# Will this change to a Trainium2 kernel pass its check?

The kernel runs 3 model parts in a row (aimv2, helium, llama1b) on the 8 cores of one Trainium2 chip. It is written with Tile and Bass and kept as a source tree under src/, which a build step joins into one file. The check builds it, runs it in the instruction-level simulator with the race detector on, and compares the outputs with a reference. The source before the change passes.

## The change

~~~diff
--- a/src/order.py
+++ b/src/order.py
@@ -1,5 +1,5 @@
 ORDER = [
-    ("columns", 0), ("load", 23, False), ("columns", 1), ("a.residual",), ("zero", 0), ("zero", 1), ("zero", 2),
+    ("columns", 0), ("load", 8, False), ("columns", 1), ("load", 15, False), ("a.residual",), ("zero", 0), ("zero", 1), ("zero", 2),
     ("warm", 8, 7), ("g.turn", 0), ("a.squares", 0), ("a.squares", 1), ("a.squares", 2), ("a.squares", 3),
     ("warm", 2, 7), ("a.root", 0), ("a.scale", 0), ("a.root", 1), ("a.turn", 0), ("warm", 7, 7), ("a.scale", 1),
     ("a.root", 2), ("a.scale", 2), ("a.turn", 1), ("warm", 1, 7), ("a.root", 3), ("a.scale", 3), ("a.turn", 2),
~~~

## Review

The change splits the entry load 23 in ORDER of src/order.py into load 8 and load 15, with columns 1 between them. What does the whole order list hold, and where do further load entries stand?

~~~text
$ cat -n src/order.py | sed -n '1,80p'
1	ORDER = [
2	    ("columns", 0), ("load", 23, False), ("columns", 1), ("a.residual",), ("zero", 0), ("zero", 1), ("zero", 2),
3	    ("warm", 8, 7), ("g.turn", 0), ("a.squares", 0), ("a.squares", 1), ("a.squares", 2), ("a.squares", 3),
4	    ("warm", 2, 7), ("a.root", 0), ("a.scale", 0), ("a.root", 1), ("a.turn", 0), ("warm", 7, 7), ("a.scale", 1),
5	    ("a.root", 2), ("a.scale", 2), ("a.turn", 1), ("warm", 1, 7), ("a.root", 3), ("a.scale", 3), ("a.turn", 2),
6	    ("warm", 2, 7), ("a.turn", 3), ("warm", 2, 7), ("a.query_key", 1, 0), ("a.query_key", 0, 0),
7	    ("a.query_key", 1, 1), ("a.scores", 1), ("a.query_key", 0, 1), ("a.values", 0), ("a.norm", 1), ("a.values", 1),
8	    ("a.turn_p", 1, "dve"), ("a.scores", 2), ("zero", 3), ("open",), ("a.mix", 1), ("a.scores", 3), ("a.norm", 2),
9	    ("a.turn_p", 2, "dve"), ("a.scores", 0), ("a.mix", 2), ("a.norm", 3), ("a.turn_p", 3, "act"), ("a.norm", 0),
10	    ("a.mix", 3), ("a.turn_p", 0, "dve"), ("a.mix", 0), ("g.turn", 1), ("consts",), ("h.fold", 0), ("h.fold", 1),
11	    ("h.fold", 2), ("warm", 14, 3), ("core",), ("a.project", 1), ("a.sums_x1", 1), ("a.project", 3), ("a.project", 2),
12	    ("a.sums_x1", 3), ("a.sums_x1", 2), ("h.fold", 3), ("h.fold", 4), ("h.fold", 5), ("a.gate", 1), ("load", 1),
13	    ("load", 1), ("a.root_x1", 1), ("a.up", 1), ("load", 1), ("a.activate", 1), ("a.root_x1", 2), ("a.finish", 1),
14	    ("h.fold", 6), ("load", 3), ("load", 1), ("a.gate", 2), ("load", 1), ("a.root_x1", 3), ("a.up", 2), ("load", 1),
15	    ("a.activate", 2), ("a.turn_hid", 1), ("a.gate", 3), ("a.finish", 2), ("h.fold", 7), ("a.down", 1),
16	    ("a.turn_hid", 2), ("a.up", 3), ("a.activate", 3), ("a.finish", 3), ("a.down", 2), ("a.turn_hid", 3),
17	    ("l.turn_keys", 1, "dve"), ("a.down", 3), ("a.fold", 1), ("l.turn_keys", 0, "dve"), ("l.turn_keys", 5, "act"),
18	    ("a.sums_y", 1), ("a.project", 0), ("l.turn_keys", 6, "act"), ("a.fold", 2), ("a.sums_x1", 0), ("a.sums_y", 2),
19	    ("l.turn_keys", 2, "dve"), ("l.turn_keys", 3, "act"), ("a.fold", 3), ("h.root", 0), ("a.rows", 1, "act"),
20	    ("a.sums_y", 3), ("load", 3), ("h.multiply", 0), ("h.root", 1), ("h.rotate", 0), ("h.multiply", 1), ("load", 3),
21	    ("h.turn", 0), ("a.rows", 3, "act"), ("h.rotate", 1), ("h.scores", 0, 1), ("h.scores", 0, 0), ("load", 1),
22	    ("h.multiply", 2), ("h.norm", 0, 1), ("h.turn", 1), ("h.norm", 0, 0), ("h.root", 2), ("h.turn_p", 0, 1, "act"),
23	    ("h.turn_p", 0, 0, "dve"), ("h.scores", 1, 0), ("load", 1), ("l.turn_keys", 4, "dve"), ("h.mix", 0),
24	    ("h.send_mix", 0), ("a.root_x1", 0), ("a.gate", 0), ("h.rotate", 2), ("a.activate", 0), ("a.up", 0),
25	    ("h.turn", 2), ("h.scores", 1, 1), ("a.finish", 0), ("h.norm", 1, 0), ("a.rows", 2, "act"), ("l.collect",),
26	    ("h.norm", 1, 1), ("h.turn_p", 1, 0, "dve"), ("load", 1), ("a.turn_hid", 0), ("load", 2), ("h.scores", 2, 0),
27	    ("h.project", 0), ("h.norm", 2, 0), ("load", 1), ("h.turn_p", 1, 1, "act"), ("l.prepare",), ("h.scores", 2, 1),
28	    ("a.down", 0), ("h.norm", 2, 1), ("l.root",), ("h.turn_p", 2, 1, "act"), ("h.turn_p", 2, 0, "act"), ("h.mix", 1),
29	    ("l.multiply",), ("h.send_mix", 1), ("l.scale",), ("h.send", 0), ("h.mix", 2), ("l.rotate",),
30	    ("l.turn_keys", 7, "act"), ("load", 1), ("l.spread",), ("a.fold", 0), ("h.send_mix", 2), ("l.score",),
31	    ("l.softmax",), ("h.project", 1), ("load", 1), ("l.turn",), ("h.write", 0), ("l.own",), ("h.send", 1), ("l.mix",),
32	    ("h.project", 2), ("h.send", 2), ("h.write", 1), ("h.write", 2), ("l.project",), ("a.rows", 0, "act"),
33	    ("warm", 4, 7), ("l.add_up",),
34	]
~~~

The diff names the entries load and columns of ORDER in src/order.py. Which lines of src/ handle these entries, and which functions do they call?

~~~text
$ grep -rnE 'ORDER|"load"|"columns"|def load|def columns|columns\(' src
src/main.py:3:from src.order import ORDER
src/main.py:21:        arena = Arena(tc, stack, BUFFERS, ORDER)
src/main.py:25:        schedule.run(kit, ORDER)
src/aimv2/norm_in.py:19:    gain = columns(kit, "aimv2_g_a").unsqueeze(2).to_broadcast([P, KD, P])
src/common/arena.py:31:def loading(first, end, order):
src/common/arena.py:34:        if step[0] == "load":
src/common/stream.py:10:    def load(self, count, gated=True):
src/common/columns.py:13:def load(kit, group):
src/common/columns.py:35:def columns(kit, name):
src/common/columns.py:44:    return columns(kit, name)[:, 0:1]
src/order.py:1:ORDER = [
src/order.py:2:    ("columns", 0), ("load", 23, False), ("columns", 1), ("a.residual",), ("zero", 0), ("zero", 1), ("zero", 2),
src/order.py:12:    ("a.sums_x1", 3), ("a.sums_x1", 2), ("h.fold", 3), ("h.fold", 4), ("h.fold", 5), ("a.gate", 1), ("load", 1),
src/order.py:13:    ("load", 1), ("a.root_x1", 1), ("a.up", 1), ("load", 1), ("a.activate", 1), ("a.root_x1", 2), ("a.finish", 1),
src/order.py:14:    ("h.fold", 6), ("load", 3), ("load", 1), ("a.gate", 2), ("load", 1), ("a.root_x1", 3), ("a.up", 2), ("load", 1),
src/order.py:20:    ("a.sums_y", 3), ("load", 3), ("h.multiply", 0), ("h.root", 1), ("h.rotate", 0), ("h.multiply", 1), ("load", 3),
src/order.py:21:    ("h.turn", 0), ("a.rows", 3, "act"), ("h.rotate", 1), ("h.scores", 0, 1), ("h.scores", 0, 0), ("load", 1),
src/order.py:23:    ("h.turn_p", 0, 0, "dve"), ("h.scores", 1, 0), ("load", 1), ("l.turn_keys", 4, "dve"), ("h.mix", 0),
src/order.py:26:    ("h.norm", 1, 1), ("h.turn_p", 1, 0, "dve"), ("load", 1), ("a.turn_hid", 0), ("load", 2), ("h.scores", 2, 0),
src/order.py:27:    ("h.project", 0), ("h.norm", 2, 0), ("load", 1), ("h.turn_p", 1, 1, "act"), ("l.prepare",), ("h.scores", 2, 1),
src/order.py:30:    ("l.turn_keys", 7, "act"), ("load", 1), ("l.spread",), ("a.fold", 0), ("h.send_mix", 2), ("l.score",),
src/order.py:31:    ("l.softmax",), ("h.project", 1), ("load", 1), ("l.turn",), ("h.write", 0), ("l.own",), ("h.send", 1), ("l.mix",),
src/steps.py:36:    "load": lambda kit, *args: kit.stream.load(*args),
src/steps.py:37:    "columns": columns.load,
src/chunks.py:13:def loads(name):
src/build.py:158:def load(name):
~~~

The grep showed that load goes to kit.stream.load in src/common/stream.py and columns to columns.load in src/common/columns.py, and that src/common/arena.py also reads the load steps. How does stream.load place and order its transfers?

~~~text
$ cat -n src/common/stream.py | sed -n '1,80p'
1	from src.common.order import wait_for
2	RING = 8
3	FIRST = 8
4	SHORT = 512
5	class Stream:
6	    def __init__(self, kit, lists):
7	        self.kit, self.issued = kit, 0
8	        self.ring = [kit.tc.alloc_semaphore(f"stream{i}") for i in range(RING)]
9	        self.chunks = (chunk for each in lists for chunk in each(kit))
10	    def load(self, count, gated=True):
11	        tc, nc = self.kit.tc, self.kit.nc
12	        for _ in range(count):
13	            chunk = next(self.chunks)
14	            landed = self.ring[self.issued % RING]
15	            cap = {} if self.issued < FIRST else {"max_dma_last_dim": SHORT}
16	            self.issued += 1
17	            done = {(landed, 16 * len(chunk)): [self.kit.arena.tile_of(chunk[0][0])[:]]}
18	            with tc.tile_critical(name=f"load{self.issued}", done=done) as section:
19	                for out, in_ in chunk:
20	                    nc.sync.dma_start(out, in_, **cap).then_inc(landed, 16)
21	            if gated and self.kit.last_matmul is not None:
22	                wait_for(tc, section, self.kit.last_matmul)
23	    def finish(self):
24	        assert next(self.chunks, None) is None, "the order leaves loads out"
~~~

The order list showed load 23 before columns 1, with gated False on that entry. How does the arena in src/common/arena.py use the load steps and the positions of steps to place memory?

~~~text
$ cat -n src/common/arena.py | sed -n '1,80p'
1	from typing import NamedTuple
2	from src.common.dims import BANK, P, PSUM, SIZE
3	LIMIT = 190 * 1024
4	START, END = "start", "end"
5	class Buffer(NamedTuple):
6	    name: str
7	    shape: tuple
8	    dtype: object
9	    born: str
10	    dies: str
11	    count: int = 1
12	    rows: int = P
13	    shared: bool = False
14	    @property
15	    def bytes(self):
16	        n = SIZE[self.dtype]
17	        for d in self.shape:
18	            n *= d
19	        return -(-n // 32) * 32
20	    def life(self, index, order):
21	        def places(steps):
22	            if steps in (START, END):
23	                return [-1 if steps == START else len(order)]
24	            if steps.startswith("load:"):
25	                return loading(*map(int, steps.split(":")[1:]), order)
26	            every = self.count == 1 or self.shared
27	            mine = [i for i, s in enumerate(order) if s[0] in steps.split() and (every or s[1] == index)]
28	            assert mine, f"{self.name}: no step {steps} {index}"
29	            return mine
30	        return min(places(self.born)), max(places(self.dies))
31	def loading(first, end, order):
32	    places, done = [], 0
33	    for i, step in enumerate(order):
34	        if step[0] == "load":
35	            if done < end and done + step[1] > first:
36	                places.append(i)
37	            done += step[1]
38	    return places
39	def lay_out(buffers, order):
40	    placed, offsets = [], {}
41	    todo = [(b, i, *b.life(i, order)) for b in buffers for i in range(b.count)]
42	    todo.sort(key=lambda x: (x[2] - x[3], -x[0].bytes))
43	    for b, i, lo, hi in todo:
44	        assert lo <= hi, (b.name, i)
45	        start = 0
46	        for s, e in sorted((s, e) for s, e, l, h in placed if l <= hi and lo <= h):
47	            if start + b.bytes <= s:
48	                break
49	            start = max(start, e)
50	        placed.append((start, start + b.bytes, lo, hi))
51	        offsets[b.name, i] = start
52	    return offsets, max(e for _, e, _, _ in placed)
53	class Arena:
54	    def __init__(self, tc, stack, buffers, order):
55	        names = [b.name for b in buffers]
56	        assert len(set(names)) == len(names), "two buffers share a name"
57	        self.buffers = {b.name: b for b in buffers}
58	        self.offsets, top = lay_out(buffers, order)
59	        assert top <= LIMIT, f"the plan needs {top} bytes of SBUF"
60	        self.sbuf = stack.enter_context(tc.tile_pool(name="arena", bufs=1))
61	        self.psum = stack.enter_context(tc.tile_pool(name="banks", bufs=1, space=PSUM))
62	        self.tiles, self.turn = {}, {}
63	    def __call__(self, name, index=0):
64	        if (name, index) not in self.tiles:
65	            b = self.buffers[name]
66	            assert index < b.count, (name, index)
67	            label = name.replace(".", "_") + f"_{index}"
68	            self.tiles[name, index] = self.sbuf.tile([b.rows, *b.shape], b.dtype, name=label, offset=self.offsets[name, index])
69	        return self.tiles[name, index]
70	    def all_of(self, name):
71	        return [self(name, i) for i in range(self.buffers[name].count)]
72	    def tile_of(self, view):
73	        return next(t for t in self.tiles.values() if t[:].tensor.name == view.tensor.name)
74	    def bank(self, ring, shape, dtype):
75	        turn = self.turn[ring] = self.turn.get(ring, -1) + 1
76	        index = ring[turn % len(ring)]
77	        return self.psum.tile(list(shape), dtype, name=f"bank{index}", offset=index * BANK)
~~~

The grep put load at line 13 and columns at line 35 of src/common/columns.py. Which tiles, queue and semaphores does columns.load use for groups 0 and 1?

~~~text
$ cat -n src/common/columns.py | sed -n '1,60p'
1	from src.common.arena import END, START, Buffer
2	from src.common.dims import BF16, F32, P
3	GROUPS = (
4	    (("aimv2_g_a", 8),),
5	    (("aimv2_g_m", 1), ("llama1b_cos", 1), ("llama1b_sin", 1)),
6	)
7	SPREAD_GAINS = ("helium_g_a", "llama1b_g_a")
8	TOTALS = [sum(n for _, n in group) for group in GROUPS]
9	BUFFERS = [Buffer(f"g.rows{i}", (P,), BF16, START, "g.turn", rows=n) for i, n in enumerate(TOTALS)]
10	BUFFERS += [Buffer(f"g.columns{i}", (n,), F32, "g.turn", END) for i, n in enumerate(TOTALS)]
11	BUFFERS += [Buffer(f"g.{name}.bf16", (2, 8), BF16, START, "g.turn") for name in SPREAD_GAINS]
12	BUFFERS += [Buffer(f"g.{name}", (2, 8), F32, "g.turn", END) for name in SPREAD_GAINS]
13	def load(kit, group):
14	    rows, at, queue = kit.arena(f"g.rows{group}"), 0, kit.nc.sync
15	    for name, n in GROUPS[group]:
16	        values = kit.ins[name]
17	        if len(values.shape) == 1:
18	            queue.dma_start(rows[at : at + n, :], values[:].rearrange("(k p) -> k p", p=P))
19	        else:
20	            width = values.shape[1]
21	            many = values[0:1, :].unsqueeze(1).to_broadcast([1, P // width, width])
22	            queue.dma_start(rows[at : at + 1, :].rearrange("o (r w) -> o r w", w=width), many)
23	        at += n
24	    if group:
25	        for name in SPREAD_GAINS:
26	            queue.dma_start(kit.arena(f"g.{name}.bf16")[:], kit.ins[name][:].rearrange("(m p k) -> p m k", p=P, m=2))
27	def turn(kit, group, ring):
28	    n = TOTALS[group]
29	    bank = kit.arena.bank(ring, [P, n], BF16)
30	    kit.nc.tensor.transpose(bank[:], kit.arena(f"g.rows{group}")[:], kit.const.eye[:n, :n])
31	    kit.nc.vector.tensor_copy(kit.arena(f"g.columns{group}")[:], bank[:])
32	    if group:
33	        for name in SPREAD_GAINS:
34	            kit.nc.vector.tensor_copy(kit.arena(f"g.{name}")[:], kit.arena(f"g.{name}.bf16")[:])
35	def columns(kit, name):
36	    for i, group in enumerate(GROUPS):
37	        at = 0
38	        for other, n in group:
39	            if other == name:
40	                return kit.arena(f"g.columns{i}")[:, at : at + n]
41	            at += n
42	    raise KeyError(name)
43	def column(kit, name):
44	    return columns(kit, name)[:, 0:1]
~~~

The grep showed def loads at line 13 of src/chunks.py. Which chunks make up the stream, and in which order?

~~~text
$ cat -n src/chunks.py | sed -n '1,80p'
1	CHUNKS = (
2	    ("a.tokens", 4),
3	    ("a.projections", 3),
4	    ("a.output", 1),
5	    ("a.hidden", 7),
6	    ("h.projections", 9),
7	    ("h.output", 4),
8	    ("l.keys", 4),
9	    ("l.projections", 6),
10	    ("l.values", 4),
11	    ("l.output", 4),
12	)
13	def loads(name):
14	    at = 0
15	    for other, n in CHUNKS:
16	        if other == name:
17	            return f"load:{at}:{at + n}"
18	        at += n
19	    raise KeyError(name)
~~~

The grep showed arena and schedule.run in src/main.py at lines 21 and 25. What is set up before the first step of ORDER?

~~~text
$ cat -n src/main.py | sed -n '1,60p'
1	from contextlib import ExitStack
2	from src import schedule
3	from src.order import ORDER
4	from src.steps import LOADS
5	from src.aimv2 import config as a_config
6	from src.aimv2 import plan as a_plan
7	from src.common import columns, consts, warm
8	from src.common.arena import Arena
9	from src.common.kit import Kit
10	from src.common.pipeline import Pipelines
11	from src.common.stream import Stream
12	from src.helium import config as h_config
13	from src.helium import plan as h_plan
14	from src.llama1b import config as l_config
15	from src.llama1b import plan as l_plan
16	BUFFERS = consts.BUFFERS + warm.BUFFERS + columns.BUFFERS + a_plan.BUFFERS + h_plan.BUFFERS + l_plan.BUFFERS
17	def input_shard_spec():
18	    return {**a_config.SHARDS, **h_config.SHARDS, **l_config.SHARDS}
19	def tile_stack_aimv2_helium_llama1b_kernel(tc, ins, outs):
20	    with ExitStack() as stack:
21	        arena = Arena(tc, stack, BUFFERS, ORDER)
22	        kit = Kit(tc, tc.nc, ins, outs, arena, stack)
23	        kit.const = consts.Consts(kit)
24	        kit.stream, kit.pipelines = Stream(kit, LOADS), Pipelines(kit)
25	        schedule.run(kit, ORDER)
~~~

The lines read so far show three openings: the sort of lay_out uses step indices, so offsets may move; the eight ring semaphores serve chunk n and chunk n+8; and the sync queue order changes. Which buffers does src/aimv2/plan.py declare, with which births, deaths and sizes?

~~~text
$ cat -n src/aimv2/plan.py | sed -n '1,80p'
1	from src.aimv2.config import HC, KD, KH, T, TILES
2	from src.common.arena import END, START, Buffer
3	from src.common.dims import BF16, CORES, F32, P
4	RECEIVED = [
5	    Buffer("a.mix_all", (KD, P), BF16, START, "a.project", TILES),
6	    Buffer("a.x1_all", (KD, P), BF16, START, "a.gate a.up", TILES),
7	    Buffer("a.x1_sums", (2 * P,), BF16, START, "a.root_x1", TILES, rows=CORES),
8	    Buffer("a.part_all", (CORES, P), BF16, START, "a.fold", TILES),
9	    Buffer("a.y_all", (KD, P), BF16, START, END, TILES),
10	    Buffer("a.y_sums", (2 * P,), BF16, START, END, TILES, rows=CORES),
11	]
12	BUFFERS = RECEIVED + [
13	    Buffer("a.x", (KD * P,), BF16, START, "a.scale", TILES),
14	    Buffer("a.xr", (TILES, P), BF16, START, "a.project"),
15	    Buffer("a.stats", (2,), F32, "a.squares", "a.scale", TILES),
16	    Buffer("a.xn", (KD * P,), BF16, "a.squares", "a.turn", TILES),
17	    Buffer("a.hT", (KD, T), BF16, "a.turn", "a.query_key a.values"),
18	    Buffer("a.w_qkv", (KD, P), BF16, START, "a.query_key a.values", 3, shared=True),
19	    Buffer("a.w_o", (KD, P), BF16, START, "a.project"),
20	    Buffer("a.w_g", (KD // 2, HC), BF16, START, "a.gate", 2, shared=True),
21	    Buffer("a.w_u", (KD // 2, HC), BF16, START, "a.up", 2, shared=True),
22	    Buffer("a.w_d", (KD * P,), BF16, START, "a.down", KH, shared=True),
23	    Buffer("a.qT", (T,), BF16, "a.query_key", "a.scores"),
24	    Buffer("a.kT", (T,), BF16, "a.query_key", "a.scores"),
25	    Buffer("a.v", (TILES, P), BF16, "a.values", "a.mix"),
26	    Buffer("a.soft", (4,), F32, "a.scores", "a.norm", TILES),
27	    Buffer("a.p", (T,), BF16, "a.scores", "a.turn_p", TILES),
28	    Buffer("a.pT", (TILES, P), BF16, "a.turn_p", "a.mix", TILES),
29	    Buffer("a.mix", (P,), BF16, "a.mix", END, TILES),
30	    Buffer("a.x1", (P,), F32, "a.project", "a.fold", TILES),
31	    Buffer("a.x1_msg", (P,), BF16, "a.project", END, TILES),
32	    Buffer("a.sq", (P,), BF16, "a.project", "a.sums_x1", TILES),
33	    Buffer("a.sums", (2 * P,), BF16, "a.sums_x1", END, TILES, rows=1),
34	    Buffer("a.sq_y", (P,), BF16, "a.fold", "a.sums_y a.fold", TILES, shared=True),
35	    Buffer("a.sums2", (2 * P,), BF16, "a.sums_y", END, TILES, rows=1, shared=True),
36	    Buffer("a.rms", (3,), F32, "a.root_x1", "a.finish", TILES),
37	    Buffer("a.tanh", (HC,), F32, "a.activate", "a.activate", TILES),
38	    Buffer("a.gate", (HC,), F32, "a.activate", "a.finish", TILES),
39	    Buffer("a.hid", (HC,), BF16, "a.finish", "a.turn_hid", TILES),
40	    Buffer("a.hidT", (KH, P), BF16, "a.turn_hid", "a.down", TILES),
41	    Buffer("a.part", (CORES, P), BF16, "a.down", END, TILES),
42	    Buffer("a.y_msg", (P,), BF16, "a.fold", END, TILES),
43	    Buffer("a.y_rows", (KD * P,), BF16, "a.rows", END, TILES),
44	]
45	IN, QK, V = (0, 1), (3, 4), (5, 2)
46	SCORE, PT, MIX = (6, 7), (0, 1), (5, 2)
47	OUT, SUMS = (0, 1), (7,)
48	GATE, UP, HIDT, DOWN = (3, 4), (5, 6), (7,), (0, 1)
49	FOLD, ROWS = (2,), (0, 1)
~~~

src/main.py joins the buffers of src/helium/plan.py into the arena. Which births, deaths and sizes does that file declare?

~~~text
$ cat -n src/helium/plan.py | sed -n '1,80p'
1	from src.chunks import loads
2	from src.common.arena import END, START, Buffer
3	from src.common.dims import BF16, CORES, F32, P
4	from src.helium.config import E, FEW, HEADS, KD, KO, QKV, TILES
5	RECEIVED = [
6	    Buffer("h.mix_all", (CORES, HEADS, P), BF16, START, "h.project", TILES),
7	    Buffer("h.few_all", (CORES, HEADS * FEW), BF16, START, "l.collect"),
8	    Buffer("h.y_all", (CORES, 2, P), BF16, START, END, TILES),
9	]
10	AT_HOME = ("h.y_all",)
11	BUFFERS = RECEIVED + [
12	    Buffer("h.q_raw", (2, KD // 4, HEADS * E), BF16, loads("h.projections"), "h.fold", 4, shared=True),
13	    Buffer("h.k_raw", (2, KD // 2, E), BF16, loads("h.projections"), "h.fold", 2, shared=True),
14	    Buffer("h.v_raw", (2, KD // 2, E), BF16, loads("h.projections"), "h.fold", 2, shared=True),
15	    Buffer("h.w", (KD, QKV), BF16, "h.fold", "h.multiply"),
16	    Buffer("h.w_part", (QKV,), F32, "h.fold", "h.fold", 2, shared=True),
17	    Buffer("h.w_o", (KO // 4, 2, P), BF16, loads("h.output"), "h.project l.collect", 4, shared=True),
18	    Buffer("h.angles", (2, TILES, E // 2), BF16, START, "h.rotate"),
19	    Buffer("h.rms", (2,), F32, "h.root", "h.rotate", TILES),
20	    Buffer("h.turn", (2, E // 2), F32, "h.rotate", "h.rotate", TILES),
21	    Buffer("h.prod", (4, HEADS + 1, E // 2), F32, "h.rotate", "h.rotate", TILES),
22	    Buffer("h.qk", (HEADS + 1, E), BF16, "h.rotate", "h.turn", TILES),
23	    Buffer("h.qT", (HEADS, P), BF16, "h.turn", "h.scores", TILES),
24	    Buffer("h.kT", (TILES, P), BF16, "h.turn", "h.scores"),
25	    Buffer("h.v", (TILES, E), BF16, "h.rotate", "h.mix"),
26	    Buffer("h.soft", (HEADS, 4), F32, "h.scores", "h.norm", TILES),
27	    Buffer("h.p", (HEADS, TILES * P), BF16, "h.scores", "h.turn_p", TILES),
28	    Buffer("h.pT", (HEADS, TILES, P), BF16, "h.turn_p", "h.mix", TILES),
29	    Buffer("h.mix", (HEADS, P), BF16, "h.send_mix", END, TILES),
30	    Buffer("h.few", (HEADS, FEW), BF16, "h.mix", END),
31	    Buffer("h.y", (2, P), BF16, "h.project", END, TILES),
32	]
33	QKV_RING, TURN, SUMS = (3, 4), (5,), (7,)
34	SCORE, PT, MIX = (6, 7), (2, 5), (0,)
35	OUT = (1,)
~~~

stream.py passes done to tile_critical with one semaphore and one count per chunk. Which pages of docs/ explain done of tile_critical and the offset of a tile?

~~~text
$ grep -rnE '^#+ .*([Cc]ritical section|completion semaphore|[Ii]nstruction order)|`done=|`done`|done=\{|offset=|explicit offset' docs
(library or docs, not printed)
~~~

The docs grep pointed to docs/trainium-docs/programming-models/02-tile.md lines 48, 108 to 149. It also showed that offset tiles may overlap, with waits added by Tile. What exactly do lines 104 to 163 say on section order, lanes and shared done semaphores?

~~~text
$ cat -n docs/trainium-docs/programming-models/02-tile.md | sed -n '104,163p'
(library or docs, not printed)
~~~

The same grep pointed to lines 48 to 66 for offset tiles. Which accesses are ordered when two such tiles overlap, and what is refused?

~~~text
$ cat -n docs/trainium-docs/programming-models/02-tile.md | sed -n '46,68p'
(library or docs, not printed)
~~~

Tile page lines 48 and 147 to 163 showed waits for overlapped tiles and for repeated increments of a shared done semaphore. Exact new offsets, the layout's top and tiles' use outside declared steps were not worked through and stay open.

## Verdict

1. The change: 8 + 15 = 23 ungated chunks remain, in the same order, but the sync transfers of columns 1 come between chunks 8 and 9. ORDER gains one entry.
2. Shared counts: src/common/stream.py lines 14 to 20 give chunks 1 and 9 the same semaphore. The Tile page says that a listed semaphore's increment waits for the previous section's count, before and after. The moved transfers use Tile's own eight semaphores, so no count mixes.
3. Queue: chunk 9 can wait for chunk 1, which stands ahead. The gain rows of columns 1 are START buffers read at g.turn (src/common/columns.py lines 9 to 34), so their life covers the earlier write. No backward wait was found.
4. Memory: lay_out sorts by life length. START lives grow by one and h.q_raw, h.k_raw and h.v_raw shrink from 90 to 89 steps, so ranks cross (a.x 1 and a.hT at 20) and offsets may move. lay_out still separates overlapping lives, and Tile adds waits between successive tiles on the same bytes.
5. Open: the greedy top against 194560 bytes was not computed. Tiles used beyond declared lives were not checked.
6. The moved offsets weigh most; they likely come out safe, so the kernel likely passes.

Forecast: passes.

## The check

~~~text
tile_stack_aimv2_helium_llama1b.py: 47 modules, 1281 lines
Relative error of output 0 in the simulator: 3.845e-03
Relative error of output 1 in the simulator: 5.928e-03
Relative error of output 2 in the simulator: 7.244e-03
1 passed
~~~

## What the pass rests on

The run passed, with relative errors of 3.845e-03, 5.928e-03 and 7.244e-03. The split makes the first Helium chunks load in the second load entry, index 3, while more of that list loads at index 72. Does the kernel still build if loading in src/common/arena.py keeps just the last of these entries?

In src/common/arena.py, loading (lines 31 to 38) collects the load entries that cover a list, and life (line 30) gives a tile declared with that list its birth at the first of them, so the split entry moves the birth of h.q_raw, h.k_raw and h.v_raw to index 3 and their bytes stay reserved from there. If just the last covering entry counts, lay_out believes these bytes free until index 72, although chunks 16 to 23 are still written at index 3. Short-lived attention tiles such as a.xn or a.hT likely get the same bytes while the raw weights wait for h.fold.

~~~diff
--- a/src/common/arena.py
+++ b/src/common/arena.py
@@ -33,7 +33,7 @@
     for i, step in enumerate(order):
         if step[0] == "load":
             if done < end and done + step[1] > first:
-                places.append(i)
+                places = [i]
             done += step[1]
     return places
 def lay_out(buffers, order):
~~~

A deadlock at the build is likely: Tile's scheduler should find a tile placed on bytes of a raw weight tile whose last use in h.fold is traced later, and it should wait for a release that cannot come. The 8 cores should never run.

~~~text
tile_stack_aimv2_helium_llama1b.py: 47 modules, 1281 lines
E   concourse.bass_interp.DeadlockException: Deadlock detected!
E   Tile a_hT_0_303 (needed by I-313, InstTensorTensor from src/aimv2/norm_in.py:20) is waiting for a slot of tag 'offset=106016 bytes=8192 bufs=1 align_bytes=32' of pool 'arena' (bufs=1); live tiles on the bytes of that tag's free slots: h_q_raw_0_212, h_q_raw_1_218, h_q_raw_2_224.
E   If tiles on the same bytes must be live at the same time, give one of them other bytes, for example with offset= or a larger ring window.
Core 0 deadlocked waiting for tile slot a_hT_0_303 (space=SB, bytes=1048576, tag=Some("offset=106016 bytes=8192 bufs=1 align_bytes=32_arena_95")) in I-313
(cores stuck: [0]; every core's waits and its program are in check.log)
1 failed
~~~

## Why

In src/common/arena.py, loading collects each load entry that covers part of a chunk list, and life takes the smallest index. With the split, chunks 16 to 23, eight of the nine h.projections chunks, come at index 3 of ORDER, and h.q_raw, h.k_raw and h.v_raw count as live from there to h.fold; the kernel passed. With just the last covering entry kept, Tile's scheduler ended the build in a deadlock: a.hT at offset 106016 waited for bytes on which h.q_raw 0, 1 and 2 were live. That run bears out the births alone; neither run isolates the shared stream semaphores or the new place of columns 1 on the sync queue. In these runs, births at the first covering load entry held, and births at the last put a.hT on live weights.

Read before the verdict: src/order.py:1-80, src/common/stream.py:1-80, src/common/arena.py:1-80, src/common/columns.py:1-60, src/chunks.py:1-80, src/main.py:1-60, src/aimv2/plan.py:1-80, src/helium/plan.py:1-80, docs/trainium-docs/programming-models/02-tile.md:104-163, docs/trainium-docs/programming-models/02-tile.md:46-68.
